# Will this change to a Trainium2 kernel pass its check?

The kernel runs 4 model parts in a row (aimv2, gmlpb, mamba370, rnnt) on the 8 cores of one Trainium2 chip. It is written with Tile and Bass and kept as a source tree under src/, which a build step joins into one file. The check builds it, runs it in the instruction-level simulator with the race detector on, and compares the outputs with a reference. The source before the change passes.

## The change

~~~diff
--- a/src/aimv2/dense.py
+++ b/src/aimv2/dense.py
@@ -60,7 +60,7 @@
         for _ in range(2):
             turned = turn.copy(nc.vector, k.dve)
         k.stream.issue("mwo01")
-        last = warm(k, k.bank[4], 8)
+        last = warm(k, k.bank[4], 18)
         finished(k, ["wposT", "bank0", "bank1"], turned, (k.pe, last))
         finished(k, "bank2", (k.act, done[2]), (k.pe, last))
 
--- a/src/aimv2/project.py
+++ b/src/aimv2/project.py
@@ -1,6 +1,7 @@
 from src.common.dims import ABC, ACT, ALU, D, F32
 from src.common.flips import flip, flip_out
 from src.common.norms import rstd
+from src.common.section import finished
 def project(k):
     nc, pe, dve = k.nc, k.pe, k.dve
     x0, x1 = k["x1_0"], k["x1_1"]
@@ -47,6 +48,7 @@
     act.hold(nc.vector, ready)
     c = dve(nc.vector.scalar_tensor_tensor(h1[:], x1[:], st[:, 5:6], k["gm_1"][:], ALU.mult, ALU.mult))
     dve.hold(nc.tensor, c)
+    finished(k, ["xo_0", "xo_1", "gm_0", "gm_1"], (dve, c))
     view, c = flip(k, k.bank[0], h1[:], 128, 4)
     pe.hold(nc.vector, c)
     for n in range(2):
--- a/src/common/exchange.py
+++ b/src/common/exchange.py
@@ -1,11 +1,9 @@
 def send(k, *moves):
     with k.tc.collective(replica_groups=[list(range(8))], shared_outs=[m[0] for m in moves], sems=len(moves)) as cc:
-        counts = []
         for sem, (out, src, pattern) in zip(cc.sems, moves):
             pattern, *sizes = pattern.split(";")
             how = "rearrange" if "S" in pattern.split("->")[0] else "repeat"
             sizes = {name: int(n) for name, n in (s.split("=") for s in sizes)}
-            counts.append(cc.remote_dma_broadcast_einops(out, src, remote_sem=sem, sizes=sizes or None, **{how: pattern}))
-        for sem, count, (out, _, _) in zip(cc.sems, counts, moves):
+            count = cc.remote_dma_broadcast_einops(out, src, remote_sem=sem, sizes=sizes or None, **{how: pattern})
             cc.wait_inc(sem, count, acquire=[out])
 
--- a/src/common/kit.py
+++ b/src/common/kit.py
@@ -17,10 +17,11 @@
         self.arena = Arena(tc.nc)
         self.bank = Banks(self)
         self.plan = {n: p for plan in plans for n, p in plan.items()}
-        self.kept, self.used, self.loose = {}, None, set()
+        self.kept, self.used = {}, None
         self.pe, self.act, self.dve, self.pool = self.engine_lanes = [Lane(tc, n) for n in ("pe", "act", "dve", "pool")]
         self.io = [Lane(tc, f"io{i}") for i in range(11)]
         self.lanes = [*self.engine_lanes, *self.io]
+        self.loose = set(self.io)
     def place(self, name, offset, shape, dtype=BF16):
         t = self.kept[name] = self.arena.place(name, offset, shape, dtype)
         if self.used is not None:
--- a/src/common/outputs.py
+++ b/src/common/outputs.py
@@ -1,25 +1,29 @@
 from src.common import exchange
 from src.common.dims import A, AB, ABC, BF16, CORES, D, SEQ
+def on_first(k):
+    return k.tc.If(k.nc.sync.partition_id() == 0)
 def gather(k, *sources):
     out = [k.nc.dram_tensor(name, [CORES, *t.shape], BF16) for name, t in sources]
     exchange.send(k, *[(g[:], t, "R p f -> S R p f") for g, (_, t) in zip(out, sources)])
     return out
 def store(k, out, g, rows):
     start = k.nc.sync.dma_start
-    start(out=out[0:480, :].rearrange("(i c j) f -> c i (j f)", c=CORES, j=SEQ), in_=g[:, 0:A, :].rearrange("c (i j) f -> c i (j f)", j=SEQ))
-    if rows >= AB:
+    with on_first(k):
+        start(out=out[0:480, :].rearrange("(i c j) f -> c i (j f)", c=CORES, j=SEQ), in_=g[:, 0:A, :].rearrange("c (i j) f -> c i (j f)", j=SEQ))
         start(out=out[480:512, :].rearrange("(c r) f -> c r f", c=8), in_=g[:, A:AB, :])
-    if rows >= ABC:
-        start(out=out[512:768, :].rearrange("(c r) f -> c r f", c=8), in_=g[:, AB:ABC, :])
+        if rows == ABC:
+            start(out=out[512:768, :].rearrange("(c r) f -> c r f", c=8), in_=g[:, AB:ABC, :])
 def gather_halves(k, y3):
     out = [k.nc.dram_tensor(f"y3_{h}", [CORES, 32, 512], BF16) for h in range(2)]
     exchange.send(k, *[(g[:], y3[:, h, :], "R (j t) f -> S R t (j f);j=4") for h, g in enumerate(out)])
     return out
 def store_halves(k, out, halves):
-    for h, g in enumerate(halves):
-        rows = out[240 * h:240 * h + 240, :].rearrange("(i c j) f -> c i (j f)", c=CORES, j=SEQ)
-        k.nc.sync.dma_start(out=rows, in_=g[:, 0:30, :].rearrange("c (i j) f -> c i (j f)", j=SEQ))
+    with on_first(k):
+        for h, g in enumerate(halves):
+            rows = out[240 * h:240 * h + 240, :].rearrange("(i c j) f -> c i (j f)", c=CORES, j=SEQ)
+            k.nc.sync.dma_start(out=rows, in_=g[:, 0:30, :].rearrange("c (i j) f -> c i (j f)", j=SEQ))
 def store_last(k, out, g):
-    for n in range(2):
-        k.nc.sync.dma_start(out=out[768:1280, 512 * n:512 * n + 512].rearrange("(c r) f -> c r f", c=8), in_=g[:, D * n:D * n + D, :])
+    with on_first(k):
+        for n in range(2):
+            k.nc.sync.dma_start(out=out[768:1280, 512 * n:512 * n + 512].rearrange("(c r) f -> c r f", c=8), in_=g[:, D * n:D * n + D, :])
 
--- a/src/gmlpb/dense_out.py
+++ b/src/gmlpb/dense_out.py
@@ -21,7 +21,8 @@
         pe.hold(nc.vector, c)
         c = dve(nc.vector.tensor_tensor(y[:], k.bank[5][0:ABC, :], k["y0_0"][:, 0:512], ALU.add))
         finished(k, "y1", (dve, c))
+        warm(k, k.bank[4], 8)
         finished(k, "send4", (dve, norm_in(k, c, k.bank[6])))
-        warm(k, k.bank[4], 8)
+        warm(k, k.bank[4], 18)
         tap_diagonals(k)
 
--- a/src/gmlpb/spatial.py
+++ b/src/gmlpb/spatial.py
@@ -21,5 +21,5 @@
         finished(k, "send3", copied[2], copied[3])
         for b in range(4):
             finished(k, f"bank{b}", (pe, pe.n), copied[b])
-        warm(k, k.bank[4], 8)
+        warm(k, k.bank[4], 12)
 
--- a/src/mamba370/link.py
+++ b/src/mamba370/link.py
@@ -32,9 +32,11 @@
     for a in (0, 2, 1, 3):
         bank, at = places[a]
         pe.hold(nc.vector, counts[3] if a == 1 else counts[a])
-        if a < 3:
-            lo, n = BEHIND[a]
-            dve(nc.vector.tensor_copy(k["gto"][:, lo:lo + n], bank[:, at + 128:at + 128 + n]))
         last = dve(nc.vector.tensor_tensor(k["gtd"][:, a, :], bank[:, at:at + 128], k["causal"][:], ALU.mult))
-    return last
+    dve.hold(nc.scalar, last)
+    for a in range(3):
+        bank, at = places[a]
+        lo, n = BEHIND[a]
+        copied = act(nc.scalar.copy(k["gto"][:, lo:lo + n], bank[:, at + 128:at + 128 + n]))
+    return last, copied
 
--- a/src/mamba370/mix.py
+++ b/src/mamba370/mix.py
@@ -2,9 +2,9 @@
 from src.common.lanes import Ring
 from src.mamba370.config import BEHIND, HEAD
 class Mix:
-    def __init__(self, k, banks, acc):
-        self.k, self.ring, self.acc = k, Ring(banks), acc
-        self.scaled, self.read, self.exp, self.freed, self.out = {}, {}, {}, 0, {}
+    def __init__(self, k, banks, columns):
+        self.k, self.ring, self.columns = k, Ring(banks), columns
+        self.scaled, self.read, self.exp, self.joined = {}, {}, {}, {}
     def spread(self, h, ready):
         k, nc = self.k, self.k.nc
         bank = self.ring.take(nc.tensor)
@@ -12,45 +12,49 @@
         c = k.pe(nc.tensor.matmul(bank[:], k["identf"][0:4, h:h + 1].to_broadcast([4, 128]), k["run"][:], start=True, stop=True))
         self.scaled[h] = (bank, c)
     def fade(self, h):
-        k, nc, rc = self.k, self.k.nc, self.k["runc"]
+        k, nc, rc, i = self.k, self.k.nc, self.k["runc"], h % 2
         bank, c = self.scaled[h]
         k.pe.hold(nc.vector, c)
+        k.dve.hold(nc.vector, self.columns)
+        k.dve.hold(nc.scalar, self.columns)
         if h:
             k.act.hold(nc.vector, self.exp[h - 1][0])
         for a in range(4):
             last = nc.vector.tensor_scalar(k["dg"][:, a, :], bank[:, 128 * a:128 * a + 128], rc[:, a, h:h + 1], 0.0, ALU.add, ALU.min)
         n = k.dve(last)
         k.pe.hold(nc.scalar, c)
-        k.dve.hold(nc.scalar, n)
-        diag = k.act(nc.scalar.activation(k["fdd"][:], k["dg"][:], ACT.Exp))
+        k.dve.hold(nc.scalar, max(n, self.joined.get(h - 2, 0)))
+        diag = k.act(nc.scalar.activation(k[f"fdd{i}"][:], k["dg"][:], ACT.Exp))
         for a, (lo, cols) in enumerate(BEHIND):
-            last = nc.scalar.activation(k["fdo"][:, lo:lo + cols], bank[:, 128 * a + 128:512], ACT.Exp, bias=rc[:, a, h:h + 1])
+            last = nc.scalar.activation(k[f"fdo{i}"][:, lo:lo + cols], bank[:, 128 * a + 128:512], ACT.Exp, bias=rc[:, a, h:h + 1])
         self.exp[h] = (diag, k.act(last))
         self.ring.give((k.act, self.exp[h][1]))
-        i = h % 2
-        k.act.hold(nc.vector, diag)
+    def join(self, h):
+        k, nc, i = self.k, self.k.nc, h % 2
+        k.act.hold(nc.vector, self.exp[h][1])
         if h > 1:
             k.pe.hold(nc.vector, self.read[h - 2])
-        k.dve(nc.vector.tensor_tensor(k[f"ltd{i}"][:], k["fdd"][:], k["gtd"][:], ALU.mult))
-        k.act.hold(nc.vector, self.exp[h][1])
-        self.freed = k.dve(nc.vector.tensor_tensor(k[f"lto{i}"][:], k["fdo"][:], k["gto"][:], ALU.mult))
+        k.dve(nc.vector.tensor_tensor(k[f"ltd{i}"][:], k[f"fdd{i}"][:], k["gtd"][:], ALU.mult))
+        self.joined[h] = k.dve(nc.vector.tensor_tensor(k[f"lto{i}"][:], k[f"fdo{i}"][:], k["gto"][:], ALU.mult))
     def product(self, h, ready):
         k, nc, i = self.k, self.k.nc, h % 2
         out = self.acc[h // 2][HEAD * i:HEAD * i + HEAD, :]
-        k.dve.hold(nc.tensor, max(self.freed, ready))
+        k.dve.hold(nc.tensor, max(self.joined[h], ready))
         for a in range(4):
             last = nc.tensor.matmul(out[:, 128 * a:128 * a + 128], k["vd"][:, a, h, :], k[f"ltd{i}"][:, a, :], start=a == 0, stop=False, skip_group_check=True)
             if a < 3:
                 lo, cols = BEHIND[a]
                 last = nc.tensor.matmul(out[:, 128 * a + 128:512], k["vd"][:, a, h, :], k[f"lto{i}"][:, lo:lo + cols], start=False, stop=a == 2, skip_group_check=True)
         self.read[h] = k.pe(last)
-    def finish(self, f):
+    def finish(self, f, engine, lane):
         k, nc, mix, send, zs = self.k, self.k.nc, self.k["mix"], self.k["send5"], self.k["zs"]
         k.pe.hold(nc.vector, self.read[2 * f + 1])
-        k.dve(nc.vector.scalar_tensor_tensor(mix[:], k["u"][:, f, :], k["skip"][:, f:f + 1], self.acc[f][:], ALU.mult, ALU.add))
-        k.dve.hold(nc.vector)
+        if f:
+            k.pool.hold(nc.vector)
+        c = k.dve(nc.vector.scalar_tensor_tensor(mix[:], k["u"][:, f, :], k["skip"][:, f:f + 1], self.acc[f][:], ALU.mult, ALU.add))
+        k.dve.hold(engine, c)
         view = lambda t: t.rearrange("p (i c j) -> p c i j", i=STEPS, c=CORES)
-        k.dve(nc.vector.tensor_tensor(send[:, :, f, 0:A].rearrange("p c (i j) -> p c i j", i=STEPS), view(mix[:, 0:480]), view(zs[:, f, 0:480]), ALU.mult))
+        lane(engine.tensor_tensor(send[:, :, f, 0:A].rearrange("p c (i j) -> p c i j", i=STEPS), view(mix[:, 0:480]), view(zs[:, f, 0:480]), ALU.mult))
         view = lambda t: t.rearrange("p (c j) -> p c j", c=CORES)
-        return k.dve(nc.vector.tensor_tensor(send[:, :, f, A:AB], view(mix[:, 480:512]), view(zs[:, f, 480:512]), ALU.mult))
+        return lane(engine.tensor_tensor(send[:, :, f, A:AB], view(mix[:, 480:512]), view(zs[:, f, 480:512]), ALU.mult))
 
--- a/src/mamba370/plan.py
+++ b/src/mamba370/plan.py
@@ -24,8 +24,10 @@
     "vd": (W + 52096, [128, 4, 4, 64], BF16),
     "gtd": (W + 54144, [128, 4, 128], BF16),
     "gto": (W + 55168, [128, 768], BF16),
-    "fdd": (W + 56704, [128, 4, 128], BF16),
-    "fdo": (W + 57728, [128, 768], BF16),
+    "fdd0": (W + 56704, [128, 4, 128], BF16),
+    "fdo0": (W + 57728, [128, 768], BF16),
+    "fdo1": (W + 16896, [128, 768], BF16),
+    "fdd1": (W + 18432, [128, 4, 128], BF16),
     "dg": (W + 59264, [128, 4, 128], F32),
     **{f"ltd{i}": (W + 61312 + 1024 * i, [128, 4, 128], BF16) for i in range(2)},
     **{f"lto{i}": (W + (63360 if i == 0 else 8192), [128, 768], BF16) for i in range(2)},
--- a/src/mamba370/sequence.py
+++ b/src/mamba370/sequence.py
@@ -1,5 +1,4 @@
-from src.aimv2.down import down_first, down_rest
-from src.common.feed import Feed
+from src.common.feed import warm
 from src.common.section import finished, section
 from src.mamba370 import link
 from src.mamba370.mix import Mix
@@ -13,41 +12,45 @@
             lane.hold(nc.tensor, c)
         ran = steps(k, p, k.bank[0])
         k.pe.hold(nc.sync)
-        k.stream.issue("rwo")
+        k.stream.issue("mwo10")
         nc.scalar.preload_act_table_set(EXP)
         p.tile(2, nc.scalar, k.act)
         p.tile(3, nc.vector, k.dve)
         p.tile(0, nc.scalar, k.act)
         p.conv(2)
-        cols = link.columns(k, ran, k.bank[0])
         p.tile(1, nc.scalar, k.act)
         p.conv(3)
-        mix = Mix(k, k.bank[5:7], None)
+        mix = Mix(k, k.bank[5:7], link.columns(k, ran, k.bank[0]))
         mix.spread(0, ran)
+        mix.fade(0)
         p.conv(0)
+        got, copied = link.links(k, p.u[3], [k.bank[1], k.bank[2], k.bank[0]])
         p.conv(1)
-        got = link.links(k, p.u[3], [k.bank[1], k.bank[2], k.bank[0]])
+        mix.spread(1, ran)
+        mix.fade(1)
         vd = link.values(k, p.u[1], k.bank[7])
+        mix.join(0)
         mix.acc = k.bank[3:5]
+        k.dve.hold(nc.tensor, got)
+        k.act.hold(nc.tensor, copied)
+        p.gate(0, k.bank[1])
         k.dve.hold(nc.tensor, p.u[1])
-        mix.fade(0)
-        mix.spread(1, ran)
-        k.dve.hold(nc.tensor, got)
-        p.gate(0, k.bank[1])
+        mix.product(0, vd)
+        mix.spread(2, ran)
+        mix.join(1)
         p.gate(1, k.bank[2])
         k.stream.release("wf", k.pe, k.pe.n)
-        feed = Feed(down_first(k, 1, k.bank[7], 2), down_rest(k, k.bank[0]))
-        k.dve.hold(nc.tensor)
-        feed.take(3)
-        for h in range(4):
-            mix.product(h, vd)
-            feed.take(4)
-            if h < 3:
-                mix.fade(h + 1)
-                if h < 2:
-                    mix.spread(h + 2, ran)
-            if h % 2:
-                end = mix.finish(h // 2)
-        finished(k, "send5", (k.dve, end))
-        feed.drain()
+        mix.fade(2)
+        mix.product(1, vd)
+        mix.spread(3, ran)
+        first = mix.finish(0, nc.gpsimd, k.pool)
+        mix.join(2)
+        mix.fade(3)
+        mix.product(2, vd)
+        mix.join(3)
+        mix.product(3, vd)
+        end = mix.finish(1, nc.vector, k.dve)
+        finished(k, "send5", (k.dve, end), (k.pool, first))
+        k.stream.issue("mwo11")
+        warm(k, k.bank[0], 14)
 
--- a/src/rnnt/last.py
+++ b/src/rnnt/last.py
@@ -1,4 +1,5 @@
-from src.common.dims import SIGMOID, LN_EXP
+from src.aimv2.down import down_first, down_rest
+from src.common.dims import LN_EXP, SIGMOID
 from src.common.feed import Feed
 from src.common.section import finished, section
 from src.mamba370 import own
@@ -10,7 +11,6 @@
     nc = k.nc
     with section(k, "last"):
         rows = biases(k, k.io[2])
-        k.stream.issue("rdn1")
         padded = k.pool(nc.gpsimd.memset(k["trC"][:], 0.0))
         nc.scalar.preload_act_table_set(LN_EXP)
         gained, squared = own.gains_out(k)
@@ -20,13 +20,17 @@
         nc.scalar.preload_act_table_set(SIGMOID)
         first.drain()
         ready = k.dve.n
+        k.stream.issue("mwo11")
         k.io[2].hold(nc.tensor, rows)
         ready = drive(k, ready)
         k.io[2].hold(nc.vector, rows)
         k.pool.hold(nc.vector, padded)
-        rest = Feed(own.w_out(k, 1, gained, lambda: None, k.bank[1]))
+        k.stream.issue("rup0")
+        k.stream.issue("rdn0")
+        rest = Feed(own.w_out(k, 1, gained, lambda: None, k.bank[1]), down_first(k, 1, k.bank[7], 2), down_rest(k, k.bank[0]))
         end = loop(k, ready, rest)
         rest.drain()
+        k.stream.issue("rdn1")
         nc.scalar.preload_act_table_set(LN_EXP)
         end = mlp(k, end)
         finished(k, "y3", (k.dve, end))
--- a/src/rnnt/loop.py
+++ b/src/rnnt/loop.py
@@ -41,7 +41,7 @@
             act(nc.scalar.activation((rg if bank is a else zg)[:], bank[:, 128:256] if bank is a else bank[:, 0:128], ACT.Sigmoid))
         if i + 1 < STEPS:
             drive_part(k, i + 1)
-        feed.take()
+        feed.take(3)
         act.hold(nc.vector, act.n - 1)
         dve(nc.vector.tensor_tensor(rn[:], rg[:], a[:, 0:128], ALU.mult))
         dve.hold(nc.vector)
--- a/src/rnnt/plan.py
+++ b/src/rnnt/plan.py
@@ -3,22 +3,22 @@
 from src.rnnt.config import DIM, GATES
 PLAN = {
     "rrow": (W + 16896, [1, GATES], BF16),
-    "rxT": (W, [128, 4, A], BF16),
-    "drive": (W + 512, [A, 3, DIM], BF16),
-    "trT": (W + 3584, [128, STEPS + 1, 128], BF16),
-    "state0": (W + 28672, [128, 128], F32),
-    "state1": (W + 29184, [128, 128], F32),
-    "hb": (W + 29696, [128, 128], BF16),
-    **{n: (W + 29952 + 512 * i, [128, 128], F32) for i, n in enumerate(("rg", "zg", "ng", "rn", "rn2", "zh", "omz", "nt"))},
-    "trC": (W + 34048, [128, 4, 64], BF16),
+    "rxT": (W + 41760, [128, 4, A], BF16),
+    "drive": (W + 42272, [A, 3, DIM], BF16),
+    "trT": (W + 45344, [128, STEPS + 1, 128], BF16),
+    "state0": (W + 48160, [128, 128], F32),
+    "state1": (W + 48672, [128, 128], F32),
+    "hb": (W + 49184, [128, 128], BF16),
+    **{n: (W + 49440 + 512 * i, [128, 128], F32) for i, n in enumerate(("rg", "zg", "ng", "rn", "rn2", "zh", "omz", "nt"))},
+    "trC": (W + 53536, [128, 4, 64], BF16),
     "bo": (W + 19968, [128, 128], BF16),
     "bmd": (W + 20224, [128, 128], BF16),
-    "x3": (W + 34560, [128, 2, 128], F32),
-    "rhn": (W + 35584, [128, 2, 128], BF16),
-    "rhT": (W + 36096, [128, 4, 64], BF16),
-    "rtmp": (W + 36608, [128, 4, 64], F32),
-    "rhid": (W + 37632, [128, 16, 64], BF16),
-    "y3": (W + 39680, [128, 2, 128], BF16),
-    "rstats": (W + 40192, [128, 24], F32),
+    "x3": (W + 54048, [128, 2, 128], F32),
+    "rhn": (W + 55072, [128, 2, 128], BF16),
+    "rhT": (W + 55584, [128, 4, 64], BF16),
+    "rtmp": (W + 56096, [128, 4, 64], F32),
+    "rhid": (W + 57120, [128, 16, 64], BF16),
+    "y3": (W + 59168, [128, 2, 128], BF16),
+    "rstats": (W + 59680, [128, 24], F32),
 }
 
--- a/src/schedule.py
+++ b/src/schedule.py
@@ -12,7 +12,7 @@
 from src.rnnt.last import last
 from src.rnnt import loads as rnnt_loads
 LOADS = [*gmlpb_loads.POSITION, *aimv2_loads.FIRST, *mamba_loads.W_IN, *aimv2_loads.DOWN[0], *gmlpb_loads.W_IN, *gmlpb_loads.W_OUT,
-         *aimv2_loads.DOWN[1], *mamba_loads.W_OUT[0], *rnnt_loads.GATES, *rnnt_loads.DENSE[:2], *mamba_loads.W_OUT[1], *rnnt_loads.DENSE[2:]]
+         *aimv2_loads.DOWN[1], *mamba_loads.W_OUT[0], *rnnt_loads.GATES, *mamba_loads.W_OUT[1], *rnnt_loads.DENSE]
 SLOT = [*range(14), 0,
         1, 2, 3,
         4, 5, 6,
@@ -20,7 +20,8 @@
         12, 13, 0,
         1, 2,
         7, 8, 9, 10,
-        11, 3, 4, 5, 6, 12, 13]
+        11, 3,
+        7, 8, 1, 2, 11]
 def run(k):
     outs = k.outs
     consts.build(k)
@@ -35,14 +36,15 @@
     exchange.send(k, (k["recv3"][:], k["send3"][:], "R f S q t -> S f R q t"))
     dense_out(k)
     exchange.send(k, (k["recv4"][:], k["send4"][:], "R p q l -> S p R q l"))
+    y1, = outputs.gather(k, ("y1_all", k["y1"][:]))
     sequence(k)
     exchange.send(k, (k["recv5"][:], k["send5"][:], "R p S f l -> S p R f l"))
     last(k)
-    first, rest, y1 = outputs.gather(k, ("y0_first", k["y0_0"][:]), ("y0_rest", k["y0_1"][:]), ("y1_all", k["y1"][:]))
-    outputs.store(k, outs[0], first, ABC)
-    outputs.store_last(k, outs[0], rest)
     outputs.store(k, outs[1], y1, ABC)
     y2, = outputs.gather(k, ("y2_all", k["y2"][:]))
     outputs.store(k, outs[2], y2, AB)
+    first, rest = outputs.gather(k, ("y0_first", k["y0_0"][:]), ("y0_rest", k["y0_1"][:]))
+    outputs.store(k, outs[0], first, ABC)
+    outputs.store_last(k, outs[0], rest)
     outputs.store_halves(k, outs[3], outputs.gather_halves(k, k["y3"]))
 
~~~

## Review

The diff adds a second pair of decay tiles, fdo1 and fdd1, at W + 16896 and W + 18432 in src/mamba370/plan.py and moves the copies of gto to the scalar engine in src/mamba370/link.py. Which tiles of the mamba370 plan lie on those bytes?

~~~text
$ cat -n src/mamba370/plan.py | sed -n '1,60p'
1	from src.common.arena import EXTRA, RECV
2	from src.common.arena import WORK as W
3	from src.common.dims import AB, BF16, CORES, F32
4	from src.mamba370.config import DIM, T
5	PLAN = {
6	    "dtap": (W + 41728, [128, 16, 128], BF16),
7	    "hn": (W + 16896, [AB, 512], BF16),
8	    "mjunk": (W + 17920, [AB, 512], BF16),
9	    "send4": (W + 18944, [128, 4, AB], BF16),
10	    "mstats": (W + 64896, [128, 8], F32),
11	    "recv4": (RECV + 8704, [128, CORES, 4, AB], BF16),
12	    "mhT": (W + 20448, [128, 4, T], BF16),
13	    "pre": (W + 24544, [128, 4, 516], BF16),
14	    "u": (W + 28672, [128, 4, T], BF16),
15	    "zs": (W + 9728, [128, 2, T], BF16),
16	    "xb": (EXTRA, [4, T], F32),
17	    "ab": (EXTRA + 2048, [4, T], F32),
18	    "dt": (EXTRA + 4096, [4, T], F32),
19	    "run": (W + 47872, [4, T], F32),
20	    "th0": (W + 49920, [128, T], BF16),
21	    "th1": (W + 50944, [128, T], BF16),
22	    "runc": (W + 51968, [128, 4, 4], F32),
23	    "dtc": (W + 52032, [128, 4, 4], F32),
24	    "vd": (W + 52096, [128, 4, 4, 64], BF16),
25	    "gtd": (W + 54144, [128, 4, 128], BF16),
26	    "gto": (W + 55168, [128, 768], BF16),
27	    "fdd": (W + 56704, [128, 4, 128], BF16),
28	    "fdo": (W + 57728, [128, 768], BF16),
29	    "dg": (W + 59264, [128, 4, 128], F32),
30	    **{f"ltd{i}": (W + 61312 + 1024 * i, [128, 4, 128], BF16) for i in range(2)},
31	    **{f"lto{i}": (W + (63360 if i == 0 else 8192), [128, 768], BF16) for i in range(2)},
32	    "mix": (W + 6144, [128, T], F32),
33	    "send5": (EXTRA + 6144, [128, CORES, 2, AB], BF16),
34	    "recv5": (RECV + 12800, [128, CORES, 2, AB], BF16),
35	    "mg": (W + 24576, [128, 16, AB], BF16),
36	    "sq": (W + 26624, [128, 16, AB], BF16),
37	    "y2": (W + 22528, [AB, DIM], BF16),
38	}
~~~

The diff rewrites the tail of links in src/mamba370/link.py so that dve masks gtd and act copies gto afterwards, and it uses a name act in that function. Where is act bound, which banks hold the link products, and what do columns, links and values hold before they read and write?

~~~text
$ cat -n src/mamba370/link.py | sed -n '1,60p'
1	from src.common.dims import ALU, BF16
2	from src.mamba370.config import BEHIND, T
3	def columns(k, ready, bank):
4	    nc, pe, dve = k.nc, k.pe, k.dve
5	    dve.hold(nc.tensor, ready)
6	    for r in range(4):
7	        for i, src in enumerate(("run", "dt")):
8	            last = nc.tensor.transpose(bank[:, 16 * i + 4 * r:16 * i + 4 * r + 4], k[src][:, 128 * r:128 * r + 128], k["identf"][0:4, 0:4])
9	    pe.hold(nc.vector, pe(last))
10	    dve(nc.vector.tensor_scalar(k["runc"][:], bank[:, 0:16].rearrange("p (r h) -> p r h", r=4), -1.0, None, ALU.mult))
11	    return dve(nc.vector.tensor_copy(k["dtc"][:], bank[:, 16:32].rearrange("p (r h) -> p r h", r=4)))
12	def values(k, ready, bank):
13	    nc, pe, dve = k.nc, k.pe, k.dve
14	    dve.hold(nc.tensor, ready)
15	    ps = bank[:].bitcast(BF16)
16	    for r in range(4):
17	        for f in range(2):
18	            last = nc.tensor.transpose(ps[:, 256 * r + 128 * f:256 * r + 128 * f + 128], k["u"][:, f, 128 * r:128 * r + 128], k["ident"][:])
19	    pe.hold(nc.vector, pe(last))
20	    dve.hold(nc.vector)
21	    dt = k["dtc"][:].rearrange("p r h -> p (r h)").unsqueeze(2).to_broadcast([128, 16, 64])
22	    return dve(nc.vector.tensor_tensor(k["vd"][:].rearrange("p r h e -> p (r h) e"), ps.rearrange("p (g e) -> p g e", e=64), dt, ALU.mult))
23	def links(k, ready, banks):
24	    nc, pe, dve, act = k.nc, k.pe, k.dve, k.act
25	    dve.hold(nc.tensor, ready)
26	    places = ((banks[0], 0), (banks[1], 0), (banks[2], 0), (banks[1], 384))
27	    counts = {}
28	    for a in (0, 2, 1, 3):
29	        bank, at = places[a]
30	        t0 = 128 * a
31	        counts[a] = pe(nc.tensor.matmul(bank[:, at:at + T - t0], k["u"][:, 2, t0:t0 + 128], k["u"][:, 3, t0:T], start=True, stop=True))
32	    for a in (0, 2, 1, 3):
33	        bank, at = places[a]
34	        pe.hold(nc.vector, counts[3] if a == 1 else counts[a])
35	        if a < 3:
36	            lo, n = BEHIND[a]
37	            dve(nc.vector.tensor_copy(k["gto"][:, lo:lo + n], bank[:, at + 128:at + 128 + n]))
38	        last = dve(nc.vector.tensor_tensor(k["gtd"][:, a, :], bank[:, at:at + 128], k["causal"][:], ALU.mult))
39	    return last
~~~

The first results showed act bound on line 24 of link.py, and hn, mjunk, send4 of src/mamba370/plan.py inside the bytes W + 16896 to W + 19456 that fdo1 and fdd1 now take. The diff also reorders LOADS and changes the slot numbers at the end of SLOT in src/schedule.py; which slots and sections surround them?

~~~text
$ cat -n src/schedule.py | sed -n '1,60p'
1	from src.aimv2 import loads as aimv2_loads
2	from src.aimv2.attention import attention
3	from src.aimv2.dense import dense
4	from src.common import consts, exchange, outputs, vectors
5	from src.common.dims import AB, ABC
6	from src.common.section import section
7	from src.gmlpb import loads as gmlpb_loads
8	from src.gmlpb.dense_out import dense_out
9	from src.gmlpb.spatial import spatial
10	from src.mamba370 import loads as mamba_loads
11	from src.mamba370.sequence import sequence
12	from src.rnnt.last import last
13	from src.rnnt import loads as rnnt_loads
14	LOADS = [*gmlpb_loads.POSITION, *aimv2_loads.FIRST, *mamba_loads.W_IN, *aimv2_loads.DOWN[0], *gmlpb_loads.W_IN, *gmlpb_loads.W_OUT,
15	         *aimv2_loads.DOWN[1], *mamba_loads.W_OUT[0], *rnnt_loads.GATES, *rnnt_loads.DENSE[:2], *mamba_loads.W_OUT[1], *rnnt_loads.DENSE[2:]]
16	SLOT = [*range(14), 0,
17	        1, 2, 3,
18	        4, 5, 6,
19	        7, 8, 9, 10, 11,
20	        12, 13, 0,
21	        1, 2,
22	        7, 8, 9, 10,
23	        11, 3, 4, 5, 6, 12, 13]
24	def run(k):
25	    outs = k.outs
26	    consts.build(k)
27	    attention(k)
28	    turn = "R e S t -> S e R t"
29	    exchange.send(k, (k["recv1a"][:], k["send1a"][:], turn), (k["recv1b"][:], k["send1b"][:], turn))
30	    with section(k, "vectors"):
31	        vectors.turn(k, k.bank[4:6])
32	    dense(k)
33	    exchange.send(k, (k["recv2"][:], k["gvn"][:].rearrange("p (s f) -> p s f", s=8), "R t S f -> S t R f"))
34	    spatial(k)
35	    exchange.send(k, (k["recv3"][:], k["send3"][:], "R f S q t -> S f R q t"))
36	    dense_out(k)
37	    exchange.send(k, (k["recv4"][:], k["send4"][:], "R p q l -> S p R q l"))
38	    sequence(k)
39	    exchange.send(k, (k["recv5"][:], k["send5"][:], "R p S f l -> S p R f l"))
40	    last(k)
41	    first, rest, y1 = outputs.gather(k, ("y0_first", k["y0_0"][:]), ("y0_rest", k["y0_1"][:]), ("y1_all", k["y1"][:]))
42	    outputs.store(k, outs[0], first, ABC)
43	    outputs.store_last(k, outs[0], rest)
44	    outputs.store(k, outs[1], y1, ABC)
45	    y2, = outputs.gather(k, ("y2_all", k["y2"][:]))
46	    outputs.store(k, outs[2], y2, AB)
47	    outputs.store_halves(k, outs[3], outputs.gather_halves(k, k["y3"]))
~~~

The hunks in sequence.py and last.py change which weight groups are issued by name, and where. Where in src are groups issued, released or taken, and where are the stream class and the slots defined?

~~~text
$ grep -rnE 'stream|\.issue\(|release\(|class |SLOT|\("(rwo|mwo|rup|rdn)|f"(rwo|mwo|rup|rdn|r|m)|"(rwo|mwo01|mwo10|mwo11|rup0|rdn0|rdn1|wf)' src
src/main.py:5:from src.common.stream import Stream
src/main.py:25:    k.stream = Stream(k, schedule.LOADS, schedule.SLOT)
src/aimv2/down.py:6:        k.stream.ready(nc.tensor, f"down{n}{f // 8}")
src/aimv2/down.py:11:                k.stream.release(f"down{n}{j}", pe, c, last=False)
src/aimv2/down.py:22:            k.stream.ready(nc.tensor, f"down{n}{f // 8}")
src/aimv2/down.py:28:                    k.stream.release(f"down{n}{j}", pe, c)
src/aimv2/norm.py:9:class Norm:
src/aimv2/project.py:10:            k.stream.ready(nc.tensor, f"wo{h // 4}")
src/aimv2/project.py:20:        k.stream.release(f"wo{j}", pe, c)
src/aimv2/dense.py:18:        k.stream.issue("wpg")
src/aimv2/dense.py:19:        k.stream.take(nc.vector)
src/aimv2/dense.py:28:                k.stream.issue(ISSUE[g])
src/aimv2/dense.py:62:        k.stream.issue("mwo01")
src/aimv2/attention.py:50:        k.stream.issue("up4")
src/aimv2/attention.py:64:        k.stream.issue("wzv")
src/aimv2/scores.py:4:class Scores:
src/aimv2/attend.py:4:class Attend:
src/aimv2/gate_up.py:20:                k.stream.ready(nc.tensor, name)
src/aimv2/gate_up.py:29:                        k.stream.release(name, pe, c)
src/schedule.py:16:SLOT = [*range(14), 0,
src/common/section.py:6:    k.stream.restart()
src/common/kit.py:4:class Banks:
src/common/kit.py:13:class Kit:
src/common/arena.py:9:SLOT = 8 * KB
src/common/arena.py:10:SLOTS = 14
src/common/arena.py:11:EXTRA = RING + SLOT * SLOTS
src/common/arena.py:12:class Arena:
src/common/feed.py:1:class Feed:
src/common/stream.py:1:from src.common.arena import RING, SLOT, SLOTS
src/common/stream.py:4:class Stream:
src/common/stream.py:7:        self.lane = [Lane(k.tc, f"slot{s}") for s in range(SLOTS)]
src/common/stream.py:24:        return self.k.place(name, RING + SLOT * s, shape)
src/common/stream.py:38:    def release(self, name, lane, count, last=True):
src/common/lanes.py:1:class Lane:
src/common/lanes.py:17:class Ring:
src/common/vectors.py:36:        lane.dma(start(out=k["hdt"][:, i:i + 1], in_=ins[f"mamba370_{n}"].unsqueeze(1), allow_slow_non_contiguous=True))
src/gmlpb/dense_in.py:28:        k.stream.ready(nc.tensor, name)
src/gmlpb/dense_in.py:62:                k.stream.ready(nc.tensor, name)
src/gmlpb/dense_in.py:69:        k.stream.release(f"win{j}", pe, pe.n)
src/gmlpb/dense_out.py:14:            k.stream.ready(nc.tensor, f"wout{h}")
(78 lines in all)
~~~

The first grep placed the slot ring in src/common/stream.py and src/common/arena.py, and the schedule lists 14 slots with a new tail. How do issue, ready, release, take and restart guard a slot, and what order do they require between LOADS and the issued names?

~~~text
$ cat -n src/common/stream.py | sed -n '1,60p'
1	from src.common.arena import RING, SLOT, SLOTS
2	from src.common.lanes import Lane
3	from src.common.section import finished
4	class Stream:
5	    def __init__(self, k, loads, slots):
6	        self.k, self.loads, self.next = k, loads, 0
7	        self.lane = [Lane(k.tc, f"slot{s}") for s in range(SLOTS)]
8	        self.slot = {load[0]: s for load, s in zip(loads, slots, strict=True)}
9	        self.holder, self.freed = {}, set()
10	        self.credit, self.arrival = {}, {}
11	        k.lanes += self.lane
12	        k.loose |= set(self.lane)
13	    def restart(self):
14	        self.credit, self.arrival = {}, {}
15	    def take(self, engine):
16	        name, shape, _ = self.loads[self.next]
17	        s = self.slot[name]
18	        old = self.holder.get(s)
19	        assert old is None or old in self.freed, f"{name} would overwrite {old}, which is still in use"
20	        for lane, count in self.credit.pop(s, ()):
21	            lane.hold(engine, count)
22	        self.holder[s] = name
23	        self.next += 1
24	        return self.k.place(name, RING + SLOT * s, shape)
25	    def issue(self, upto):
26	        k = self.k
27	        while upto not in self.holder.values() or self.holder[self.slot[upto]] != upto:
28	            name, _, parts = self.loads[self.next]
29	            t, lane = self.take(k.nc.sync), self.lane[self.slot[name]]
30	            for where, src in parts(k):
31	                lane.dma(k.nc.sync.dma_start(out=t[where], in_=src))
32	            self.arrival[name] = lane.n
33	            finished(k, name, (lane, lane.n))
34	    def ready(self, engine, *names):
35	        for name in names:
36	            if name in self.arrival:
37	                self.lane[self.slot[name]].hold(engine, self.arrival[name])
38	    def release(self, name, lane, count, last=True):
39	        s = self.slot[name]
40	        arrived = [(self.lane[s], self.arrival[name])] if name in self.arrival else []
41	        finished(self.k, name, *arrived, (lane, count))
42	        if last:
43	            self.credit[s] = ((lane, count),)
44	            self.freed.add(name)
~~~

The diff adds a finished call to project.py and makes the set loose start with the io lanes in src/common/kit.py, where the first grep placed Banks and Kit. What do place, used and loose record?

~~~text
$ cat -n src/common/kit.py | sed -n '1,70p'
1	from src.common.arena import Arena
2	from src.common.dims import BF16
3	from src.common.lanes import Lane
4	class Banks:
5	    def __init__(self, k):
6	        self.k = k
7	    def __getitem__(self, b):
8	        if isinstance(b, slice):
9	            return [self[i] for i in range(8)[b]]
10	        if self.k.used is not None:
11	            self.k.used[f"bank{b}"] = self.k.arena.bank[b]
12	        return self.k.arena.bank[b]
13	class Kit:
14	    def __init__(self, tc, ins, outs, plans):
15	        self.tc, self.nc = tc, tc.nc
16	        self.ins, self.outs = {n: t[:] for n, t in ins.items()}, [o[:] for o in outs]
17	        self.arena = Arena(tc.nc)
18	        self.bank = Banks(self)
19	        self.plan = {n: p for plan in plans for n, p in plan.items()}
20	        self.kept, self.used, self.loose = {}, None, set()
21	        self.pe, self.act, self.dve, self.pool = self.engine_lanes = [Lane(tc, n) for n in ("pe", "act", "dve", "pool")]
22	        self.io = [Lane(tc, f"io{i}") for i in range(11)]
23	        self.lanes = [*self.engine_lanes, *self.io]
24	    def place(self, name, offset, shape, dtype=BF16):
25	        t = self.kept[name] = self.arena.place(name, offset, shape, dtype)
26	        if self.used is not None:
27	            self.used[name] = t
28	        return t
29	    def __getitem__(self, name):
30	        if name not in self.kept:
31	            return self.place(name, *self.plan[name])
32	        if self.used is not None:
33	            self.used[name] = self.kept[name]
34	        return self.kept[name]
~~~

The grep placed stream.restart in src/common/section.py, whose finished call the diff adds to project.py and changes in sequence.py. What does finished record for a tile, and what is waited for at a section's start and end?

~~~text
$ cat -n src/common/section.py | sed -n '1,60p'
1	from contextlib import contextmanager
2	@contextmanager
3	def section(k, name):
4	    for lane in k.lanes:
5	        lane.restart()
6	    k.stream.restart()
7	    k.used, k.early, done = {}, {}, {}
8	    with k.tc.tile_critical(name=name, done=done):
9	        yield
10	        ends = [(lane, lane.n) for lane in k.lanes if lane.n and lane not in k.loose]
11	        for tensor_name, tensor in k.used.items():
12	            for lane, count in k.early.get(tensor_name, ends):
13	                done.setdefault((lane.sem, count), []).append(tensor[:])
14	        for lane in k.lanes:
15	            if lane.n:
16	                done.setdefault((lane.sem, lane.n), [])
17	    k.used = None
18	def finished(k, names, *at):
19	    for n in [names] if isinstance(names, str) else names:
20	        k.early[n] = at
~~~

The section lines showed that a tile without a finished entry waits for every lane not in loose, so the io lanes leave that list; the stream lines showed take asserting freed holders. In link.py links writes banks[2], bank 0 in the sequence.py hunk, holding ready alone, while columns now runs later. Who uses io lanes, and where are conv and tile defined?

~~~text
$ grep -rnE 'def (conv|tile|gate|steps)\b|k\.io\b|\bio\[|\.loose|W_OUT = |DENSE = |GATES = ' src
src/aimv2/norm.py:17:        self.ready[i] = self.k.io[i % XT].n
src/aimv2/norm.py:22:            k.io[i % XT].hold(nc.vector, self.ready[i])
src/aimv2/norm.py:27:            k.io[i % XT].hold(nc.scalar, self.ready[i])
src/aimv2/norm.py:39:        k.io[i % XT].hold(nc.vector, self.ready[i])
src/aimv2/dense.py:15:        rows = constants(k, k.io[0])
src/aimv2/dense.py:44:        k.io[0].hold(nc.tensor, rows)
src/aimv2/dense.py:45:        k.io[0].hold(nc.vector, rows)
src/aimv2/attention.py:20:        ga, w = k.io[XT], k.io[XT + 1:]
src/aimv2/attention.py:47:        own = own_rows(k, k.io[XT + 4])
src/aimv2/attention.py:49:        rows = vectors.load(k, k.io[XT + 5])
src/aimv2/attention.py:79:        finished(k, list(vectors.PLAN), (k.io[XT + 5], rows))
src/aimv2/attention.py:80:        finished(k, ["xo_0", "xo_1", "gm_0", "gm_1"], (k.io[XT + 4], own))
src/aimv2/loads.py:17:    k.io[i % XT].dma(k.nc.sync.dma_start(out=k[f"xt{i % XT}"][:], in_=k.ins["aimv2_x"][128 * i:128 * i + 128, :]))
src/common/section.py:10:        ends = [(lane, lane.n) for lane in k.lanes if lane.n and lane not in k.loose]
src/common/kit.py:20:        self.kept, self.used, self.loose = {}, None, set()
src/common/stream.py:12:        k.loose |= set(self.lane)
src/gmlpb/loads.py:19:W_OUT = [(f"wout{h}", [ABC, 8, DIM], _w_out(h)) for h in range(2)]
src/mamba370/project.py:22:    def tile(self, f, engine, lane):
src/mamba370/project.py:30:    def conv(self, f):
src/mamba370/project.py:38:    def gate(self, f, bank):
src/mamba370/project.py:50:def steps(k, project, bank):
src/mamba370/loads.py:13:W_OUT = [[(f"mwo{n}{h}", [128, 8, 512], _out(n, h)) for h in range(2)] for n in range(2)]
src/rnnt/last.py:12:        rows = biases(k, k.io[2])
src/rnnt/last.py:23:        k.io[2].hold(nc.tensor, rows)
src/rnnt/last.py:25:        k.io[2].hold(nc.vector, rows)
src/rnnt/loads.py:13:GATES = [(f"rin{h}", [128, 2, 3, 512], _gates("rnnt_w_in", h, [(0, 0, 3)])) for h in range(2)]
src/rnnt/loads.py:15:DENSE = [("rwo", [128, 4, 512], _plain("rnnt_w_o", 0, 512, 0, 512))]
~~~

The grep placed conv, tile and gate in src/mamba370/project.py and the io users in norm.py, dense.py, attention.py, loads.py and last.py. Following u[3] and bank 0 from the sequence.py hunk: what do conv(3), conv(0), tile and gate hold, and can any of their waits order the bank 0 reads of columns ahead of links?

~~~text
$ cat -n src/mamba370/project.py | sed -n '1,75p'
1	from src.common.dims import A, AB, ACT, ALU, CORES, STEPS
2	from src.common.lanes import Ring
3	from src.mamba370.config import DT, T, VAL, Z
4	def in_order(k):
5	    nc, recv, hT = k.nc, k["recv4"], k["mhT"]
6	    k.pool(nc.gpsimd.memset(k["pre"][:, :, 0:4], 0.0))
7	    ready = []
8	    for t, (engine, lane) in enumerate(((nc.vector, k.dve), (nc.scalar, k.act), (nc.vector, k.dve), (nc.gpsimd, k.pool))):
9	        copy = engine.copy if engine is nc.scalar else engine.tensor_copy
10	        ready.append((lane, lane(copy(hT[:, t, 0:480].rearrange("p (i c j) -> p i c j", i=STEPS, c=CORES), recv[:, :, t, 0:A].rearrange("p c (i j) -> p i c j", i=STEPS)))))
11	    ready.append((k.dve, k.dve(nc.vector.tensor_copy(hT[:, :, 480:512].rearrange("p k (c j) -> p k c j", c=CORES), recv[:, :, :, A:AB].rearrange("p c k j -> p k c j")))))
12	    return ready
13	class Project:
14	    def __init__(self, k, banks, conv_banks):
15	        self.k, self.ring, self.conv_ring, self.evac, self.turned = k, Ring(banks), Ring(conv_banks), {}, 0
16	        self.u, self.last = {}, {}
17	    def dense(self, bank, lo, m):
18	        k = self.k
19	        for kt in range(4):
20	            last = k.nc.tensor.matmul(bank[0:m, :], k["wf"][:, kt, lo:lo + m], k["mhT"][:, kt, :], start=kt == 0, stop=kt == 3)
21	        return k.pe(last)
22	    def tile(self, f, engine, lane):
23	        k, bank = self.k, self.ring.take(self.k.nc.tensor)
24	        c = self.dense(bank, VAL + 128 * f, 128)
25	        k.pe.hold(engine, c)
26	        copy = engine.copy if engine is k.nc.scalar else engine.tensor_copy
27	        n = lane(copy(k["pre"][:, f, 4:516], bank[:]))
28	        self.ring.give((lane, n))
29	        self.evac[f] = (lane, n)
30	    def conv(self, f):
31	        k, nc, bank = self.k, self.k.nc, self.conv_ring.take(self.k.nc.tensor)
32	        lane, n = self.evac[f]
33	        lane.hold(nc.tensor, n)
34	        for j in range(4):
35	            last = nc.tensor.matmul(bank[:], k["dtap"][:, 4 * f + j, :], k["pre"][:, f, 1 + j:513 + j], start=j == 0, stop=j == 3)
36	        self.u[f] = self.silu(k["u"][:, f, :], bank, k.pe(last))
37	        self.conv_ring.give((k.dve, self.u[f]))
38	    def gate(self, f, bank):
39	        c = self.dense(bank, Z + 128 * f, 128)
40	        return self.silu(self.k["zs"][:, f, :], bank, c)
41	    def silu(self, out, bank, ready):
42	        k, th = self.k, self.k[f"th{self.turned % 2}"]
43	        k.pe.hold(k.nc.scalar, ready)
44	        k.dve.hold(k.nc.scalar, self.last.get(self.turned % 2, 0))
45	        c = k.act(k.nc.scalar.activation(th[:], bank[:], ACT.Tanh))
46	        k.act.hold(k.nc.vector, c)
47	        self.last[self.turned % 2] = n = k.dve(k.nc.vector.scalar_tensor_tensor(out, th[:], 1.0, bank[:], ALU.add, ALU.mult))
48	        self.turned += 1
49	        return n
50	def steps(k, project, bank):
51	    nc, act, dve, pe = k.nc, k.act, k.dve, k.pe
52	    hf, xb, ab, dt, run = (k[n] for n in ("hf", "xb", "ab", "dt", "run"))
53	    pe.hold(nc.vector, project.dense(bank, DT, 4))
54	    c = dve(nc.vector.tensor_scalar(xb[:], bank[0:4, :], hf[:, 0:1], None, ALU.add))
55	    dve.hold(nc.scalar, c)
56	    act(nc.scalar.activation(ab[:], xb[:], ACT.Abs))
57	    act.hold(nc.scalar)
58	    act(nc.scalar.activation(ab[:], ab[:], ACT.Exp, scale=-1.0))
59	    act.hold(nc.scalar)
60	    c = act(nc.scalar.activation(ab[:], ab[:], ACT.Ln, bias=1.0))
61	    act.hold(nc.vector, c)
62	    dve(nc.vector.scalar_tensor_tensor(dt[:], xb[:], 0.0, ab[:], ALU.max, ALU.add))
63	    dve.hold(nc.vector)
64	    dve(nc.vector.tensor_scalar(xb[:], dt[:], hf[:, 1:2], -1.0, ALU.mult, ALU.mult))
65	    dve.hold(nc.vector)
66	    return dve(nc.vector.tensor_tensor_scan(run[:], k["ones"][0:4, 0:1].to_broadcast([4, T]), xb[:], 0.0, ALU.mult, ALU.add))
~~~

Lines 30 to 48 showed conv holding only its ring credit and evac on tensor, and u[3], stored at line 36, predates columns in the new sequence.py order; conv reads no dtc or runc. To settle bank 0: which banks does Project get, and what does spread in mix.py hold on tensor before links?

~~~text
$ grep -rnE 'Project\(|ring\.(take|give)|hold\(nc\.tensor|bank\[|hold\(self|k\.dve\.hold|spread\(|conv\(|tile\(' src/mamba370
src/mamba370/mix.py:8:    def spread(self, h, ready):
src/mamba370/mix.py:10:        bank = self.ring.take(nc.tensor)
src/mamba370/mix.py:11:        k.dve.hold(nc.tensor, ready)
src/mamba370/mix.py:12:        c = k.pe(nc.tensor.matmul(bank[:], k["identf"][0:4, h:h + 1].to_broadcast([4, 128]), k["run"][:], start=True, stop=True))
src/mamba370/mix.py:21:            last = nc.vector.tensor_scalar(k["dg"][:, a, :], bank[:, 128 * a:128 * a + 128], rc[:, a, h:h + 1], 0.0, ALU.add, ALU.min)
src/mamba370/mix.py:24:        k.dve.hold(nc.scalar, n)
src/mamba370/mix.py:27:            last = nc.scalar.activation(k["fdo"][:, lo:lo + cols], bank[:, 128 * a + 128:512], ACT.Exp, bias=rc[:, a, h:h + 1])
src/mamba370/mix.py:29:        self.ring.give((k.act, self.exp[h][1]))
src/mamba370/mix.py:40:        k.dve.hold(nc.tensor, max(self.freed, ready))
src/mamba370/mix.py:51:        k.dve.hold(nc.vector)
src/mamba370/link.py:5:    dve.hold(nc.tensor, ready)
src/mamba370/link.py:8:            last = nc.tensor.transpose(bank[:, 16 * i + 4 * r:16 * i + 4 * r + 4], k[src][:, 128 * r:128 * r + 128], k["identf"][0:4, 0:4])
src/mamba370/link.py:10:    dve(nc.vector.tensor_scalar(k["runc"][:], bank[:, 0:16].rearrange("p (r h) -> p r h", r=4), -1.0, None, ALU.mult))
src/mamba370/link.py:11:    return dve(nc.vector.tensor_copy(k["dtc"][:], bank[:, 16:32].rearrange("p (r h) -> p r h", r=4)))
src/mamba370/link.py:14:    dve.hold(nc.tensor, ready)
src/mamba370/link.py:15:    ps = bank[:].bitcast(BF16)
src/mamba370/link.py:25:    dve.hold(nc.tensor, ready)
src/mamba370/link.py:31:        counts[a] = pe(nc.tensor.matmul(bank[:, at:at + T - t0], k["u"][:, 2, t0:t0 + 128], k["u"][:, 3, t0:T], start=True, stop=True))
src/mamba370/link.py:37:            dve(nc.vector.tensor_copy(k["gto"][:, lo:lo + n], bank[:, at + 128:at + 128 + n]))
src/mamba370/link.py:38:        last = dve(nc.vector.tensor_tensor(k["gtd"][:, a, :], bank[:, at:at + 128], k["causal"][:], ALU.mult))
src/mamba370/project.py:20:            last = k.nc.tensor.matmul(bank[0:m, :], k["wf"][:, kt, lo:lo + m], k["mhT"][:, kt, :], start=kt == 0, stop=kt == 3)
src/mamba370/project.py:22:    def tile(self, f, engine, lane):
src/mamba370/project.py:23:        k, bank = self.k, self.ring.take(self.k.nc.tensor)
src/mamba370/project.py:27:        n = lane(copy(k["pre"][:, f, 4:516], bank[:]))
src/mamba370/project.py:28:        self.ring.give((lane, n))
src/mamba370/project.py:30:    def conv(self, f):
src/mamba370/project.py:31:        k, nc, bank = self.k, self.k.nc, self.conv_ring.take(self.k.nc.tensor)
src/mamba370/project.py:33:        lane.hold(nc.tensor, n)
src/mamba370/project.py:35:            last = nc.tensor.matmul(bank[:], k["dtap"][:, 4 * f + j, :], k["pre"][:, f, 1 + j:513 + j], start=j == 0, stop=j == 3)
src/mamba370/project.py:37:        self.conv_ring.give((k.dve, self.u[f]))
src/mamba370/project.py:44:        k.dve.hold(k.nc.scalar, self.last.get(self.turned % 2, 0))
src/mamba370/project.py:45:        c = k.act(k.nc.scalar.activation(th[:], bank[:], ACT.Tanh))
src/mamba370/project.py:47:        self.last[self.turned % 2] = n = k.dve(k.nc.vector.scalar_tensor_tensor(out, th[:], 1.0, bank[:], ALU.add, ALU.mult))
src/mamba370/project.py:54:    c = dve(nc.vector.tensor_scalar(xb[:], bank[0:4, :], hf[:, 0:1], None, ALU.add))
src/mamba370/sequence.py:11:        p = Project(k, k.bank[1:3], k.bank[3:5])
src/mamba370/sequence.py:13:            lane.hold(nc.tensor, c)
src/mamba370/sequence.py:14:        ran = steps(k, p, k.bank[0])
src/mamba370/sequence.py:18:        p.tile(2, nc.scalar, k.act)
src/mamba370/sequence.py:19:        p.tile(3, nc.vector, k.dve)
src/mamba370/sequence.py:20:        p.tile(0, nc.scalar, k.act)
(66 lines in all)
~~~

Project takes banks 1 to 3 and 3 to 5 as exclusive slices, and spread holds ran on tensor, so no printed tensor hold past u[3] stands between columns and links. The first grep placed Lane and Ring in src/common/lanes.py: does hold wait for exactly the given count, and does take on a fresh Ring wait for anything more?

~~~text
$ cat -n src/common/lanes.py | sed -n '1,40p'
1	class Lane:
2	    def __init__(self, tc, name):
3	        self.sem, self.n, self.seen = tc.alloc_semaphore(name), 0, {}
4	    def restart(self):
5	        self.n, self.seen = 0, {}
6	    def __call__(self, inst, by=1):
7	        inst.then_inc(self.sem, by)
8	        self.n += by
9	        return self.n
10	    def dma(self, inst):
11	        return self(inst, 16)
12	    def hold(self, engine, count=None):
13	        count = self.n if count is None else count
14	        if count > self.seen.get(engine.engine, 0):
15	            engine.wait_ge(self.sem, count)
16	            self.seen[engine.engine] = count
17	class Ring:
18	    def __init__(self, items):
19	        self.items, self.turn = list(items), -1
20	        self.credit = [None] * len(self.items)
21	    def restart(self):
22	        self.credit = [None] * len(self.items)
23	    def take(self, *engines):
24	        self.turn += 1
25	        credit = self.credit[self.turn % len(self.items)]
26	        for lane, count in credit or ():
27	            for engine in engines:
28	                lane.hold(engine, count)
29	        return self.items[self.turn % len(self.items)]
30	    def give(self, *credit, back=0):
31	        self.credit[(self.turn - back) % len(self.items)] = credit
~~~

Lane.hold issues wait_ge for exactly the given count, and take waits just on recorded credit, so bank 0 in link.py lacks a wait for the dve counts of columns. The outputs.py hunk adds tc.If, which a build could refuse earlier: what do the docs state of tc.If and of the race detector's ordering?

~~~text
$ grep -rnE 'tc\.If\(|[Rr]ace detect|data race|happens.before' docs
(library or docs, not printed)
~~~

The docs grep showed tc.If as a documented form in the Tile page, and in the PSUM page at line 206 that the race detector rejects unordered accesses of two engines to one bank quadrant; the lines did not show the limits of tc.If. The bank 0 hazard stays unguarded on the lines read. Does the check of the changed kernel report it?

## Verdict

1. The change moves columns in src/mamba370/sequence.py from before tile(1) and conv(3) to after both. Its two dve operations (link.py 10 and 11) read bank 0.
2. links (link.py 25) makes the tensor engine hold only u[3], then writes bank 0 through banks[2] in its second matmul. Before, u[3] was counted on dve after columns, so that wait also covered both reads. Now u[3] is N, and the reads are N+1 and N+2.
3. Between them, spread(0) holds ran, older than u[3], on a fresh Ring; fade(0) holds vector and scalar; conv(0) holds evac[0] and the credit of bank 3, which is u[2] (project.py 31 to 37). Lane.hold waits for exactly its count, so the matmul may overwrite bank 0 before dve has read it.
4. Bank 1 is closed by evac[0]. Bank 2 is closed through u[3]: the act copy of tile(1) precedes the tanh of conv(3) on act. The later overwrite by gate is closed by the holds on got and copied.
5. fdo1 and fdd1 share bytes with hn, mjunk and send4 of earlier work; the release by Tile is likely but open. The loose io lanes, slot order, relocated rnnt tiles, project.py finished call, and tc.If with the gathers were not traced to the end and stay open; they weigh less.
6. Step 2 weighs most: an unordered pair on bank 0, hence a data race.

Forecast: data race.

## The check

~~~text
tile_stack_aimv2_gmlpb_mamba370_rnnt.py: 50 modules, 1851 lines
E   concourse.bass_interp.WorkerRaceCondition: Worker process crashed during simulation: 1 (exit code 1), 2 (exit code 1), 3 (exit code 1), 4 (exit code 1), 5 (exit code 1), 6 (exit code 1), 7 (exit code 1), 8 (exit code 1)
E   Worker 1 raised bass_rust.PsumBankConflict: PSUM bank conflict (core 0): PE WRITE(bank0) and the earlier DVE READ(bank0) both use PSUM bank 0, partitions 0-31, and nothing orders them: the earlier instruction is DVE instruction #207 and engine PE is only synchronized with DVE instructions through #205. Two engines may not access one 2048-byte PSUM bank within the same 32-partition quadrant at the same time, reads included and whether or not their bytes overlap (here partitions 0-127 on DVE and 0-127 on PE): the bank is one single-ported RAM per partition and the hardware does not arbitrate. On trn2 the NEFF runs to completion and NRT reports TRAINIUM_NC_ERROR_TYPE_PSUM_COLLISION (NRT_EXEC_COMPLETED_WITH_ERR, code 1004), a colliding read can return corrupted data and a colliding Activation or DVE write is mostly dropped; measured for every pairing of a PE write, an Activation read or write and a DVE read or write in one block, clean across quadrants and across banks. Order the two with a semaphore wait, or put them on different banks. (neuron-cc's scheduler fences such pairs, in a
E   Prior Instruction I-2414 : DVE TensorCopy out=[dt.float32@timed_kernel/dtc_2413_set:[[16, 128], [1, 16]]] in=[dt.float32@bank0_set+16:[[512, 128], [1, 16]]]  update:S[dve]++1 layer=timed_kernel
E   Current Instruction I-2444 :  PE Matmult out=[dt.float32@bank0_set:[[512, 128], [1, 256]]] in=[dt.bfloat16@timed_kernel/u_2380_set+1792:[[2048, 128], [1, 256]], dt.bfloat16@timed_kernel/u_2380_set+1280:[[2048, 128], [1, 128]]] start_tensor_calc=True stop_tensor_calc=True tile_size=(128, 128) tile_position=(0, 0)  update:S[pe]++1 layer=timed_kernel
E   Prior READ AP: PhysicalAccessPattern(ap=[[512, 128], [1, 16]], offset=16, dtype=dt.float32, dynamic_ap_info=None, memref='bank0', memsetref='bank0_set', shape_register=None, bass_ap=None)
E   Current WRITE AP: PhysicalAccessPattern(ap=[[512, 128], [1, 256]], offset=0, dtype=dt.float32, dynamic_ap_info=None, memref='bank0', memsetref='bank0_set', shape_register=None, bass_ap=None)
E   Prior Instruction Traceback:
E     File "test_sim_stack_aimv2_gmlpb_mamba370_rnnt.py", line 1161, in test_tile_stack_aimv2_gmlpb_mamba370_rnnt
E       _rtest()
E     File "test_sim_stack_aimv2_gmlpb_mamba370_rnnt.py", line 867, in test_tile_stack_aimv2_gmlpb_mamba370_rnnt
E       _ret = tile_stack_aimv2_gmlpb_mamba370_rnnt_kernel(tc, ins, outs)
E     File "src/main.py:26, in tile_stack_aimv2_gmlpb_mamba370_rnnt_kernel
E       schedule__run(k)
E     File "src/schedule.py:40, in schedule__run
E       mamba370_sequence__sequence(k)
E     File "src/mamba370/sequence.py:23, in mamba370_sequence__sequence
E       mix = mamba370_mix__Mix(k, k.bank[5:7], mamba370_link__columns(k, ran, k.bank[0]))
E     File "src/mamba370/link.py:11, in mamba370_link__columns
E       return dve(nc.vector.tensor_copy(k["dtc"][:], bank[:, 16:32].rearrange("p (r h) -> p r h", r=4)))
E   Current Instruction Traceback:
E     File "test_sim_stack_aimv2_gmlpb_mamba370_rnnt.py", line 1161, in test_tile_stack_aimv2_gmlpb_mamba370_rnnt
E       _rtest()
E     File "test_sim_stack_aimv2_gmlpb_mamba370_rnnt.py", line 867, in test_tile_stack_aimv2_gmlpb_mamba370_rnnt
E       _ret = tile_stack_aimv2_gmlpb_mamba370_rnnt_kernel(tc, ins, outs)
E     File "src/main.py:26, in tile_stack_aimv2_gmlpb_mamba370_rnnt_kernel
E       schedule__run(k)
E     File "src/schedule.py:40, in schedule__run
E       mamba370_sequence__sequence(k)
E     File "src/mamba370/sequence.py:27, in mamba370_sequence__sequence
E       got, copied = mamba370_link__links(k, p.u[3], [k.bank[1], k.bank[2], k.bank[0]])
E     File "src/mamba370/link.py:31, in mamba370_link__links
E       counts[a] = pe(nc.tensor.matmul(bank[:, at:at + mamba370_config__T - t0], k["u"][:, 2, t0:t0 + 128], k["u"][:, 3, t0:mamba370_config__T], start=True, stop=True))
E   (The other workers' errors are in this exception's `raised`, and on stderr.)
1 failed
~~~

## Finding the cause

The check reported the bank 0 pair as unordered: DVE instruction 207, the dtc copy of link.py line 11, against the matmul of line 31, with PE synchronized through 205. This patch hands links the count that columns returned and Mix keeps as columns. Does the check accept the order then, and does anything else surface?

The PsumBankConflict names the dtc copy of src/mamba370/link.py line 11, DVE instruction 207, which reads bank 0, and the second matmul of links at line 31, which writes bank 0. PE is synchronized with DVE only through 205. The change moved columns in src/mamba370/sequence.py behind conv(3), so the final dve operation of conv(3), counted by p.u[3], comes before the two dve reads of columns. links still receives p.u[3] as ready and holds tensor on that count at link.py line 25. Before the change, columns ran before conv(3), and the wait on u[3] covered both reads. spread(0) and conv(0), which lie between, hold older dve counts and an act count taken ahead of columns.

~~~diff
--- a/src/mamba370/sequence.py
+++ b/src/mamba370/sequence.py
@@ -24,7 +24,7 @@
         mix.spread(0, ran)
         mix.fade(0)
         p.conv(0)
-        got, copied = link.links(k, p.u[3], [k.bank[1], k.bank[2], k.bank[0]])
+        got, copied = link.links(k, mix.columns, [k.bank[1], k.bank[2], k.bank[0]])
         p.conv(1)
         mix.spread(1, ran)
         mix.fade(1)
~~~

The bank 0 conflict should disappear, because mix.columns is the dve count of the dtc copy, later than u[3], and so it covers both reads of bank 0 and the u tiles that links reads. The check likely passes, though the hazards left open, such as the loose io lanes, may still surface.

~~~text
tile_stack_aimv2_gmlpb_mamba370_rnnt.py: 50 modules, 1851 lines
Relative error of output 0 in the simulator: 3.386e-03
Relative error of output 1 in the simulator: 5.303e-03
Relative error of output 2 in the simulator: 7.127e-03
Relative error of output 3 in the simulator: 8.397e-03
1 passed
~~~

## Why

In src/mamba370/sequence.py the change moved columns behind conv(3), while links still held the tensor engine on p.u[3]. Lane.hold waits for the count it is given, and u[3] now preceded the two dve reads of bank 0 in link.py, lines 10 and 11. The second matmul of links (line 31) writes bank 0, and no other tensor wait in between reached those reads. The first run raised PsumBankConflict for the dtc copy, DVE instruction 207, with PE synchronized through 205. Handing links mix.columns, the dve count of that copy, was the sole edit, and the check then passed.

Here a tensor wait on u[3] covered the reads of bank 0 while columns ran before conv(3), no longer covered them once columns ran after it, and a wait on the count that columns returned held.

Read before the verdict: src/mamba370/plan.py:1-60, src/mamba370/link.py:1-60, src/schedule.py:1-60, src/common/stream.py:1-60, src/common/kit.py:1-70, src/common/section.py:1-60, src/mamba370/project.py:1-75, src/common/lanes.py:1-40.
